# Will this change to a Trainium2 kernel pass its check?

The kernel runs 3 model parts in a row (gemma1b, dsv2, olmo1) on the 8 cores of one Trainium2 chip. It is written with Tile and Bass and kept as a source tree under src/, which a build step joins into one file. The check builds it, runs it in the instruction-level simulator with the race detector on, and compares the outputs with a reference. The source before the change passes.

## The change

~~~diff
--- a/src/dsv2/config.py
+++ b/src/dsv2/config.py
@@ -3,7 +3,6 @@
 SCALE = 0.093819419
 HIDDEN = [(128 * j, min(128, FF - 128 * j)) for j in range(6)]
 PAD = 128 * 6 - FF
-LAST = 64
 GROUPS = ((0, 48), (48, 80), (128, 128))
 def half(g):
     return divmod(GROUPS[g][0], 128)
--- a/src/dsv2/inputs.py
+++ b/src/dsv2/inputs.py
@@ -2,7 +2,7 @@
 from src.common.consts import Batch
 from src.common.kit import BF
 from src.common.stream import tiles
-from src.dsv2.config import FF, HIDDEN, LAST, PAD
+from src.dsv2.config import FF, HIDDEN, PAD
 def load_small(k):
     batch = Batch(k, k.pool, "dsv2_small")
     for name in ("cos", "sin"):
@@ -24,8 +24,10 @@
         k.m["d_pad"] = k.pool.done(k.nc.gpsimd.memset(k.sb[name][:, 16 * FF : 16 * FF + PAD], 0.0))
 def load_down(k, after):
     down, n = k.ins["dsv2_w_down"], HIDDEN[-1][1]
-    k.pool.wait(after, k.pool.last)
-    zeros = k.pool.done(k.nc.gpsimd.memset(k.sb["d_down"][32:LAST, 5, :], 0.0))
+    k.pool.wait(after)
+    for rows in (slice(32, 64), slice(64, 128)):
+        k.pool.wait(k.pool.last)
+        zeros = k.m["d_down zeros"] = k.pool.done(k.nc.gpsimd.memset(k.sb["d_down"][rows, 5, :], 0.0))
     for j in range(5):
         k.m.setdefault("d_down", []).append(k.stream.load(k.sb["d_down"][:, j : j + 1, :], tiles(down, j, j + 1), after))
     k.m["d_down"].append(k.stream.load(k.sb["d_down"][0:n, 5, :], down[640:684, :], zeros))
--- a/src/dsv2/mlp.py
+++ b/src/dsv2/mlp.py
@@ -1,6 +1,6 @@
 from src.common.kit import ACT, ALU
 from src.common.ops import act_copy, activate, copy, mm, tt
-from src.dsv2.config import FF, GROUPS, HIDDEN, LAST, half
+from src.dsv2.config import FF, GROUPS, HIDDEN, half
 def _product(k, g, j, w, bank):
     (_, n), (h, c0), h0 = GROUPS[g], half(g), HIDDEN[j][0]
     k.pe.wait(k.m["d_pad"], k.m[w], k.m["xg", h], k.banks.free[bank])
@@ -10,8 +10,9 @@
     return t
 def zero_rows(k):
     for g in range(3):
-        k.pool.wait(k.pool.last)
-        k.m["d_zeros"] = k.pool.done(k.nc.gpsimd.memset(k.sb[f"d_hid{g}"][32:LAST, 5, :], 0.0))
+        for rows in (slice(32, 64), slice(64, 128)):
+            k.pool.wait(k.pool.last)
+            k.m["d_zeros"] = k.pool.done(k.nc.gpsimd.memset(k.sb[f"d_hid{g}"][rows, 5, :], 0.0))
 def up_tile(k, g, j, banks):
     sb, (c0, n), size = k.sb, GROUPS[g], HIDDEN[j][1]
     for w, bank, out in (("d_gate", banks[0], sb["d_a"]), ("d_up", banks[1], sb[f"d_hid{g}"])):
@@ -35,8 +36,7 @@
     for s in range(4):
         m = 2 * (4 * quad + s) + i
         for j in range(6):
-            rows = slice(0, LAST if j == 5 else 128)
-            t = mm(k, y[:, s, :], sb["d_down"][rows, j, 128 * m : 128 * m + 128], sb[f"d_hid{g}"][rows, j, :], j == 0, j == 5, mark=j == 5)
+            t = mm(k, y[:, s, :], sb["d_down"][:, j, 128 * m : 128 * m + 128], sb[f"d_hid{g}"][:, j, :], j == 0, j == 5, mark=j == 5)
     lane = k.act if on_act else k.dve
     lane.wait(t)
     out = src[:, 4 * quad : 4 * quad + 4, i, :]
--- a/src/dsv2/out.py
+++ b/src/dsv2/out.py
@@ -31,7 +31,7 @@
         t = mm(k, k.banks.acc(bank, 128, 1), sb["x2_sq"][:, m, _cols(g)], sb["ones"][:, 0:1], m == 0, m == 1, mark=m == 1)
     k.dve.wait(t)
     a = k.banks.free[bank] = copy(k.dve, sb["xg_src"].bitcast(F32)[:, g, 128:129], k.banks.acc(bank, 128, 1))
-    before = [k.m["y0b", 2], k.m["y0_rows", 2].read] if g else []
+    before = [k.m["y0b", 2]] if g else []
     k.m["xg", g] = k.exchange.gather(sb[f"xg{g}"].bitcast(I32)[:], sb["xg_src"].bitcast(I32)[:, g, :], "R p c -> S p R c", after=[a, k.m["xg_src", g], *before])
 def token_scales(k, g, bank):
     sb = k.sb
--- a/src/olmo1/project.py
+++ b/src/olmo1/project.py
@@ -34,7 +34,7 @@
 def rotate(k, bank, qkv_bank):
     sb, dve = k.sb, k.dve
     qkv = k.banks.acc(qkv_bank, 128, 288).rearrange("p (t b) -> p t b", t=6)
-    dve.wait(k.m["o_qkv"], k.m["o_scale"])
+    dve.wait(k.m["o_qkv"], k.m["o_scale"], k.m["y0_rows", 2].read)
     a = tt(dve, sb["o_qk"][:], qkv[:, 0:4, :], over_tiles(sb["o_scale"][:], 4), ALU.mult)
     k.m["o_vT"] = k.banks.free[qkv_bank] = tt(dve, sb["o_vT"][:].rearrange("p (h b) -> p h b", h=2), qkv[:, 4:6, :], over_tiles(sb["o_scale"][:], 2), ALU.mult)
     k.pe.wait(a, k.m["o_rot"], k.banks.free[bank])
--- a/src/schedule.py
+++ b/src/schedule.py
@@ -69,7 +69,6 @@
     attend.softmax(k, (2, 3))
     qkv.values(k, 2)
     turn_x.own_x(k, 6)
-    inputs.load_down(k, 0, 2, k.pe.last)
     attend.turn_probs(k, 0, 4)
     attend.turn_probs(k, 1, 5)
     attend.mix(k, 7)
@@ -85,9 +84,9 @@
     act_tables.use(k, "gelu")
 def stream_for_dsv2(k):
     done = [k.m["x1", 2], k.m["y_attn"]]
-    d_inputs.load_tiles(k, "w_q", 4, 10, k.m["hT", 0])
-    inputs.load_down(k, 2, 7)
-    d_inputs.load_tiles(k, "w_q", 10, 16)
+    inputs.load_down(k, 0, 3, k.m["hT", 0])
+    inputs.load_down(k, 3, 7)
+    d_inputs.load_tiles(k, "w_q", 4, 16)
     d_inputs.load_tiles(k, "w_lift", 0, 4)
     d_inputs.load_tiles(k, "w_o", 0, 16)
     d_inputs.pad(k, done)
@@ -105,11 +104,12 @@
             fold.fold_tile(k, "wkv", i)
     for j in range(7):
         up(1, j)
-        if j > 1:
-            fold.fold_tile(k, "wq", 2 * j - 4), fold.fold_tile(k, "wq", min(2 * j - 3, 8))
-    gemma1b_down(k, 0, (4, 5, 6))
-    act_tables.use(k, "exp")
-    gemma1b_down(k, 1, (7, 4, 5))
+    act_tables.use(k, "exp")
+    for n, bank in enumerate((4, 5, 6, 7, 4, 5)):
+        mlp.down_part(k, n // 3, n % 3, bank, n % 3 == 1)
+        for i in {0: (0, 1), 1: (2, 3), 3: (4, 5), 4: (6, 7)}.get(n, ()):
+            fold.fold_tile(k, "wq", i)
+    fold.fold_tile(k, "wq", 8)
     fold.fold_lift(k)
     late(0), late(1), late(2)
     finish.start(k, 0, 7)
@@ -156,7 +156,6 @@
     project.latents(k, 1, 4)
     project.rotate_keys(k, 1, 3)
     queries(k, 1, (5, 6, 7))
-    finish.rows(k, 1, (0, 1))
     lift_half(k, 0, (4, 5, 2, 3))
     d_attend.scores(k, 0, 0, 6)
     d_attend.scores(k, 0, 1, 7)
@@ -178,7 +177,6 @@
     d_attend.turn_probs(k, 1, 1, 3)
     d_attend.mix(k, 1, 0, 6)
     d_attend.mix(k, 1, 1, 7)
-    finish.rows(k, 2, (0, 1))
     turn_keys(k, (2, 3), 1, 2, 3)
     d_out.w_o(k, 0, 4)
     d_out.residual(k, 0, 4)
@@ -190,15 +188,14 @@
     d_out.residual(k, 1, 5)
     turn_keys(k, (6, 7), 5)
     d_out.send(k, 1, 1)
-    turn_keys(k, (6, 7), 6, 7)
+    finish.rows(k, 1, (2, 3))
     o_project.prepare(k)
     d_mlp.zero_rows(k)
 def stream_for_olmo1(k):
     for i in range(3):
         for k0 in (0, 8):
             o_inputs.load_projection(k, i, k0, k0 + 8, ())
-    for part in (2, 3, 4):
-        o_inputs.load_values(k, part, k.m["keys read", part] if part < 4 else k.m["y0_rows", 2].read)
+    o_inputs.load_values(k, 2, k.m["keys read", 2])
 def dsv2_mlp_and_olmo1(k):
     up = lambda g, j: d_mlp.up_tile(k, g, j, UP[j % 2])
     def down(g, *quads, banks=(0, 1, 2, 3)):
@@ -211,13 +208,16 @@
     d_mlp.act(k, 0)
     up(1, 0)
     down(0, 0, 1, 2, 3, banks=(4, 5, 6, 7))
+    turn_keys(k, (4, 5), 6, 7)
+    o_inputs.load_values(k, 3, k.m["keys read", 3])
+    up(1, 1)
     turn_keys(k, (4, 5), 8, 9)
-    up(1, 1)
-    turn_keys(k, (4, 5), 10, 11)
     up(1, 2)
     d_mlp.finish(k, 0, 6)
     o_project.send(k)
+    finish.rows(k, 2, (4, 5))
     up(1, 3)
+    turn_keys(k, (6, 7), 10, 11)
     for part in (0, 1):
         o_inputs.load_values(k, part, k.m["keys read", part + 4])
     o_inputs.load_wo(k, k.m["y1b", 0])
@@ -233,6 +233,7 @@
         o_project.project(k, i, 5)
     o_project.token_scales(k, 4)
     down(1, 2, 3)
+    o_inputs.load_values(k, 4, k.m["y0_rows", 2].read)
     o_inputs.load_values(k, 5, k.m["d_y", 1].read)
     o_project.rotate(k, 4, 5)
     up(2, 1)
~~~

## Review

The diff moves load_down, finish.rows, turn_keys and load_values calls in src/schedule.py, so their new order on the engines must be seen against the old one. What stands around the hunks in lines 60 to 139: which loads, banks and turns surround the moved calls?

~~~text
$ cat -n src/schedule.py | sed -n '60,139p'
60	    qkv.turn_rotated(k, "k", 2, 0)
61	    qkv.rotate(k, "q", 1, 0)
62	    qkv.turn_rotated(k, "q", 0, 1)
63	    qkv.values(k, 1)
64	    qkv.project(k, "v", 2)
65	    inputs.load_up(k, "w_up", 6, 9, k.pe.last)
66	    attend.scores(k, 0, 2)
67	    qkv.turn_rotated(k, "q", 1, 0)
68	    attend.scores(k, 1, 3)
69	    attend.softmax(k, (2, 3))
70	    qkv.values(k, 2)
71	    turn_x.own_x(k, 6)
72	    inputs.load_down(k, 0, 2, k.pe.last)
73	    attend.turn_probs(k, 0, 4)
74	    attend.turn_probs(k, 1, 5)
75	    attend.mix(k, 7)
76	def gemma1b_out(k):
77	    consts.turn_gains(k, 6)
78	    fold.turn_tables(k, 7)
79	    warm(k, 8, 5)
80	    d_inputs.load_kv(k, [k.m["mix"], k.m["kr", "q", 1], k.m["xo"]])
81	    d_inputs.load_tiles(k, "w_q", 0, 4)
82	    out.w_o(k, 0)
83	    for g in range(3):
84	        out.residual(k, g, (1, 6, 7)[g], 0)
85	    act_tables.use(k, "gelu")
86	def stream_for_dsv2(k):
87	    done = [k.m["x1", 2], k.m["y_attn"]]
88	    d_inputs.load_tiles(k, "w_q", 4, 10, k.m["hT", 0])
89	    inputs.load_down(k, 2, 7)
90	    d_inputs.load_tiles(k, "w_q", 10, 16)
91	    d_inputs.load_tiles(k, "w_lift", 0, 4)
92	    d_inputs.load_tiles(k, "w_o", 0, 16)
93	    d_inputs.pad(k, done)
94	    d_inputs.load_up(k, "gate", 0, 4, done)
95	UP = ((0, 2), (1, 3))
96	def gemma1b_down(k, g, banks=(0, 1, 2)):
97	    for c in range(3):
98	        mlp.down_part(k, g, c, banks[c], c == 1)
99	def gemma1b_mlp(k):
100	    up = lambda g, j: mlp.up_tile(k, g, j, UP[j % 2])
101	    late = lambda j: mlp.late_tile(k, 2, j, UP[j % 2])
102	    for j in range(7):
103	        up(0, j)
104	        for i in {1: (0, 1), 2: (2, 3), 3: (4, 5), 4: (6, 7), 5: (8,)}.get(j, ()):
105	            fold.fold_tile(k, "wkv", i)
106	    for j in range(7):
107	        up(1, j)
108	        if j > 1:
109	            fold.fold_tile(k, "wq", 2 * j - 4), fold.fold_tile(k, "wq", min(2 * j - 3, 8))
110	    gemma1b_down(k, 0, (4, 5, 6))
111	    act_tables.use(k, "exp")
112	    gemma1b_down(k, 1, (7, 4, 5))
113	    fold.fold_lift(k)
114	    late(0), late(1), late(2)
115	    finish.start(k, 0, 7)
116	    late(3)
117	    finish.end(k, 0, 4)
118	    late(4)
119	    finish.send(k, 0, 5)
120	    finish.start(k, 1, 6)
121	    late(5)
122	    finish.end(k, 1, 7)
123	    late(6)
124	    finish.send(k, 1, 4)
125	    act_tables.use(k, "gelu")
126	    mlp.late_act(k, 2)
127	    act_tables.use(k, "exp")
128	def queries(k, g, banks):
129	    for part, bank in zip((2, 0, 1), banks):
130	        project.query_tile(k, g, part, bank)
131	    project.rotate_queries(k, g, banks[0])
132	def lift_half(k, g, banks):
133	    a, b, c, d = banks
134	    lift.latent_squares(k, g)
135	    lift.keys(k, g, 0, a)
136	    lift.keys(k, g, 1, b)
137	    lift.latent_scales(k, g, c)
138	    lift.values(k, g, d)
139	    lift.scale_keys(k, g, 0, a)
~~~

Lines 60 to 139 showed the loads and banks around the first hunks: fold tiles of wq now run after down parts with banks 4 to 7. Still from the hunks at 156 to 233 of src/schedule.py: in what order do turn_keys, finish.rows, load_values and project.send run?

~~~text
$ cat -n src/schedule.py | sed -n '140,219p'
140	    lift.scale_keys(k, g, 1, b)
141	def turn_keys(k, banks, *halves):
142	    for n in halves:
143	        o_keys.turn_half(k, n // 2, n % 2, banks[n % 2], n % 2 == 1)
144	def stream_for_mlp(k):
145	    for name, first in (("gate", 4), ("up", 0)):
146	        for k0 in range(first, 16, 4):
147	            d_inputs.load_up(k, name, k0, k0 + 4, k.m["yr", 0])
148	    d_inputs.load_down(k, k.m["folded"])
149	    k.m["kT free"] = k.m["up done", 2]
150	def dsv2_attention(k):
151	    project.latents(k, 0, 4)
152	    project.rotate_keys(k, 0, 3)
153	    queries(k, 0, (5, 6, 7))
154	    gemma1b_down(k, 2)
155	    finish.rows(k, 0, (3, 4))
156	    project.latents(k, 1, 4)
157	    project.rotate_keys(k, 1, 3)
158	    queries(k, 1, (5, 6, 7))
159	    finish.rows(k, 1, (0, 1))
160	    lift_half(k, 0, (4, 5, 2, 3))
161	    d_attend.scores(k, 0, 0, 6)
162	    d_attend.scores(k, 0, 1, 7)
163	    d_attend.softmax(k, 0, (6, 7))
164	    lift_half(k, 1, (4, 5, 0, 1))
165	    for chunk, free in ((0, k.m["query", 1, 1]), (1, k.m["query", 1, 1]), (2, [k.m["kn", 1, 1], k.m["d_v", 1]])):
166	        o_inputs.load_keys(k, chunk, free)
167	    d_attend.turn_probs(k, 0, 0, 2)
168	    d_attend.turn_probs(k, 0, 1, 3)
169	    d_attend.mix(k, 0, 0, 6)
170	    d_attend.mix(k, 0, 1, 7)
171	    d_attend.scores(k, 1, 0, 4)
172	    d_attend.scores(k, 1, 1, 5)
173	    d_attend.softmax(k, 1, (4, 5))
174	    turn_keys(k, (0, 1), 0)
175	    finish.start(k, 2, 0)
176	    finish.end(k, 2, 1)
177	    d_attend.turn_probs(k, 1, 0, 2)
178	    d_attend.turn_probs(k, 1, 1, 3)
179	    d_attend.mix(k, 1, 0, 6)
180	    d_attend.mix(k, 1, 1, 7)
181	    finish.rows(k, 2, (0, 1))
182	    turn_keys(k, (2, 3), 1, 2, 3)
183	    d_out.w_o(k, 0, 4)
184	    d_out.residual(k, 0, 4)
185	    turn_keys(k, (6, 7), 4)
186	    d_out.send(k, 0, 0)
187	    d_out.w_o(k, 1, 5)
188	    for chunk in (3, 4, 5):
189	        o_inputs.load_keys(k, chunk, k.m["d_out", 1] if chunk == 3 else k.m["keys read", chunk - 4])
190	    d_out.residual(k, 1, 5)
191	    turn_keys(k, (6, 7), 5)
192	    d_out.send(k, 1, 1)
193	    turn_keys(k, (6, 7), 6, 7)
194	    o_project.prepare(k)
195	    d_mlp.zero_rows(k)
196	def stream_for_olmo1(k):
197	    for i in range(3):
198	        for k0 in (0, 8):
199	            o_inputs.load_projection(k, i, k0, k0 + 8, ())
200	    for part in (2, 3, 4):
201	        o_inputs.load_values(k, part, k.m["keys read", part] if part < 4 else k.m["y0_rows", 2].read)
202	def dsv2_mlp_and_olmo1(k):
203	    up = lambda g, j: d_mlp.up_tile(k, g, j, UP[j % 2])
204	    def down(g, *quads, banks=(0, 1, 2, 3)):
205	        for n in quads:
206	            d_mlp.down(k, g, n // 2, n % 2, banks[n], n % 2 == 1)
207	    d_out.token_scales(k, 0, 5)
208	    act_tables.use(k, "silu")
209	    for j in range(6):
210	        up(0, j)
211	    d_mlp.act(k, 0)
212	    up(1, 0)
213	    down(0, 0, 1, 2, 3, banks=(4, 5, 6, 7))
214	    turn_keys(k, (4, 5), 8, 9)
215	    up(1, 1)
216	    turn_keys(k, (4, 5), 10, 11)
217	    up(1, 2)
218	    d_mlp.finish(k, 0, 6)
219	    o_project.send(k)
~~~

The diff adds a wait on y0_rows and moves load_values, whose waits use the name keys read. Following those names and the zeros and exchange names of the diff: which files set and read y0_rows, keys read, d_zeros, d_down zeros and y0b?

~~~text
$ grep -rnE 'y0_rows|y1_rows|keys read|d_zeros|d_down|y0b|_rows"|load_values|o_vals|o_values|def turn_keys|o_qk"|o_qkv|o_rot|o_scale"' src
src/olmo1/inputs.py:9:def load_values(k, part, after):
src/olmo1/project.py:6:    temp = sb.tiny("o_rot_t", [128, 128], F32)
src/olmo1/project.py:10:    k.m["o_rot"] = stt(dve, sb.tiny("o_rot", [128, 128], BF)[:], k.c["swap128"], k.g["sin"], temp[:], ALU.mult, ALU.add)
src/olmo1/project.py:27:            k.m["o_qkv"] = mm(k, out[:, part, :], k.sb["o_w"][:, j, 128 * part : 128 * part + 128], k.sb["o_cg"][:, j, :], j == 0, j == 15, mark=j == 15)
src/olmo1/project.py:30:    scale = sb.tiny("o_scale", [128, 48], F32)
src/olmo1/project.py:33:    k.m["o_scale"] = k.banks.free[bank] = rsqrt(k, scale[:], scale[:], var, 1.0, sb["eps"][:])
src/olmo1/project.py:37:    dve.wait(k.m["o_qkv"], k.m["o_scale"])
src/olmo1/project.py:38:    a = tt(dve, sb["o_qk"][:], qkv[:, 0:4, :], over_tiles(sb["o_scale"][:], 4), ALU.mult)
src/olmo1/project.py:39:    k.m["o_vT"] = k.banks.free[qkv_bank] = tt(dve, sb["o_vT"][:].rearrange("p (h b) -> p h b", h=2), qkv[:, 4:6, :], over_tiles(sb["o_scale"][:], 2), ALU.mult)
src/olmo1/project.py:40:    k.pe.wait(a, k.m["o_rot"], k.banks.free[bank])
src/olmo1/project.py:42:    t = mm(k, rot, sb["o_rot"][:], sb["o_qk"][:].rearrange("p a b -> p (a b)"), True, True, mark=True)
src/olmo1/plan.py:13:    at = row("D", 40960, ("o_e", [96, 128], F32), ("o_p", [96, 128], BF), ("o_pT", [128, 96], BF), ("o_qk", [128, 4, 48], BF),
src/olmo1/out.py:19:    k.m["y2_rows"] = k.exchange.gather(k.sb["y2_all"][:], tok[:], "R p c -> S p R c", after=[a])
src/olmo1/keys.py:8:    k.m["keys read", chunk] = t
src/main.py:22:    k.out_rows = [nc.dram_tensor(f"y0_rows{g}", [8, 16, 1152], BF, addr_space="Shared") for g in range(3)]
src/gemma1b/inputs.py:26:def load_down(k, k0, k1, after=()):
src/gemma1b/finish.py:16:    k.m["y0b", g] = k.m["norm free", g % 2] = tt(k.dve, y, sb[f"yg{g % 2}"][:], sb["x1"][:, :, own(g)], ALU.add)
src/gemma1b/finish.py:18:        k.m["y0 sq", g] = squares(k, y, k.m["y0b", g], sb[f"nsq{g % 2}"][:])
src/gemma1b/finish.py:26:                                      "R p f -> S p R f", after=[a, k.m["y0b", g]])
src/gemma1b/finish.py:29:    k.pe.wait(k.m["y0b", g])
src/gemma1b/finish.py:37:    k.m["y0_rows", g] = k.exchange.gather(k.out_rows[g][:, :, :], sb["y0_tok"][:], "R p f -> S R p f", after=done)
src/gemma1b/finish.py:38:    k.m["y0 read"] = k.m["y0_rows", g].read
src/schedule.py:72:    inputs.load_down(k, 0, 2, k.pe.last)
src/schedule.py:89:    inputs.load_down(k, 2, 7)
src/schedule.py:141:def turn_keys(k, banks, *halves):
src/schedule.py:148:    d_inputs.load_down(k, k.m["folded"])
src/schedule.py:189:        o_inputs.load_keys(k, chunk, k.m["d_out", 1] if chunk == 3 else k.m["keys read", chunk - 4])
src/schedule.py:201:        o_inputs.load_values(k, part, k.m["keys read", part] if part < 4 else k.m["y0_rows", 2].read)
src/schedule.py:222:        o_inputs.load_values(k, part, k.m["keys read", part + 4])
src/schedule.py:236:    o_inputs.load_values(k, 5, k.m["d_y", 1].read)
src/schedule.py:256:    for name, arrival in (("y0_rows0", k.m["y0_rows", 0]), ("y0_rows1", k.m["y0_rows", 1]), ("y0_rows2", k.m["y0_rows", 2]), ("y1_all0", k.m["y1_rows", 0])):
src/schedule.py:269:    k.finished.output(k.pool, "y2_all", k.m["y2_rows"])
src/schedule.py:270:    k.finished.output(k.pool, "y1_all1", k.m["y1_rows", 1])
src/dsv2/inputs.py:25:def load_down(k, after):
src/dsv2/inputs.py:28:    zeros = k.pool.done(k.nc.gpsimd.memset(k.sb["d_down"][32:LAST, 5, :], 0.0))
src/dsv2/inputs.py:30:        k.m.setdefault("d_down", []).append(k.stream.load(k.sb["d_down"][:, j : j + 1, :], tiles(down, j, j + 1), after))
src/dsv2/inputs.py:31:    k.m["d_down"].append(k.stream.load(k.sb["d_down"][0:n, 5, :], down[640:684, :], zeros))
src/dsv2/mlp.py:14:        k.m["d_zeros"] = k.pool.done(k.nc.gpsimd.memset(k.sb[f"d_hid{g}"][32:LAST, 5, :], 0.0))
src/dsv2/mlp.py:19:        k.dve.wait(t, k.m["r2", half(g)[0]], k.m.get("d_a free"), k.m["d_zeros"])
src/dsv2/mlp.py:34:    k.pe.wait(k.m["d_down"], k.m["d_hid", g], k.banks.free[bank])
(47 lines in all)
~~~

The grep found o_qk placed by a row call at line 13 of src/olmo1/plan.py, and one o_qk writer at src/olmo1/project.py:38, right after line 37, where the change adds a wait. From that line, which offsets do o_qk, the value tiles and the key tiles have?

~~~text
$ cat -n src/olmo1/plan.py | sed -n '1,40p'
1	from src.common.kit import BF, F32
2	def place(k):
3	    row = k.sb.row
4	    row("B", 0, ("o_kT", [128, 96, 128], BF), ("o_w", [128, 16, 768], BF))
5	    row("B", 24576 + 8192, ("y2_all", [48, 8, 256], BF))
6	    row("C", 0, ("o_keys", [128, 4, 16, 128], BF))
7	    at = row("C", 0, ("o_v0", [128, 64, 128], BF), ("y1T", [128, 8, 2, 48], BF), ("o_c", [128, 16, 48], BF), ("o_sq", [128, 16, 48], BF),
8	             ("o_mix", [128, 8, 2, 48], BF))
9	    assert at <= 22656
10	    row("D", 36864, ("o_v1", [128, 16, 128], BF))
11	    at = row("D", 46272, ("o_v2", [128, 16, 128], BF), ("o_wo", [128, 16, 256], BF))
12	    assert at == 58560
13	    at = row("D", 40960, ("o_e", [96, 128], F32), ("o_p", [96, 128], BF), ("o_pT", [128, 96], BF), ("o_qk", [128, 4, 48], BF),
14	             ("o_vT", [128, 96], F32), ("o_q", [128, 96], BF), ("o_qxk", [128, 96], F32))
15	    assert at <= 43712
16	    row("D", 25600, ("o_cg", [128, 16, 48], BF))
17	    row("D", 31232, ("o_s", [128, 96], F32))
~~~

The first grep of names showed no placement of y0_tok, d_hid or d_down: its pattern names neither y0_tok nor d_hid, and its listing stops short of the 47 lines. Following those names, where are all row and at placements of the tree, with their byte offsets, so that sharing of bytes can be worked out?

~~~text
$ grep -rnE 'row\(|at\("|\.place\(|\.at\(|\("[a-z0-9_]+", \[[0-9]+, |f"d_hid|y0_tok|yg[{0-9]' src
src/olmo1/project.py:6:    temp = sb.tiny("o_rot_t", [128, 128], F32)
src/olmo1/project.py:10:    k.m["o_rot"] = stt(dve, sb.tiny("o_rot", [128, 128], BF)[:], k.c["swap128"], k.g["sin"], temp[:], ALU.mult, ALU.add)
src/olmo1/project.py:11:    k.m["ones_f"] = k.pool.done(k.nc.gpsimd.memset(sb.tiny("ones_f", [128, 1], F32)[:], 1.0))
src/olmo1/project.py:30:    scale = sb.tiny("o_scale", [128, 48], F32)
src/olmo1/plan.py:4:    row("B", 0, ("o_kT", [128, 96, 128], BF), ("o_w", [128, 16, 768], BF))
src/olmo1/plan.py:5:    row("B", 24576 + 8192, ("y2_all", [48, 8, 256], BF))
src/olmo1/plan.py:6:    row("C", 0, ("o_keys", [128, 4, 16, 128], BF))
src/olmo1/plan.py:7:    at = row("C", 0, ("o_v0", [128, 64, 128], BF), ("y1T", [128, 8, 2, 48], BF), ("o_c", [128, 16, 48], BF), ("o_sq", [128, 16, 48], BF),
src/olmo1/plan.py:8:             ("o_mix", [128, 8, 2, 48], BF))
src/olmo1/plan.py:10:    row("D", 36864, ("o_v1", [128, 16, 128], BF))
src/olmo1/plan.py:11:    at = row("D", 46272, ("o_v2", [128, 16, 128], BF), ("o_wo", [128, 16, 256], BF))
src/olmo1/plan.py:13:    at = row("D", 40960, ("o_e", [96, 128], F32), ("o_p", [96, 128], BF), ("o_pT", [128, 96], BF), ("o_qk", [128, 4, 48], BF),
src/olmo1/plan.py:14:             ("o_vT", [128, 96], F32), ("o_q", [128, 96], BF), ("o_qxk", [128, 96], F32))
src/olmo1/plan.py:16:    row("D", 25600, ("o_cg", [128, 16, 48], BF))
src/olmo1/plan.py:17:    row("D", 31232, ("o_s", [128, 96], F32))
src/olmo1/out.py:9:    y2 = sb.tiny("y2b", [128, 2, 48], BF)
src/olmo1/out.py:13:    tok = k.sb.tiny("y2_tok", [48, 256], BF)
src/main.py:19:    gemma_plan.place(k)
src/main.py:20:    dsv2_plan.place(k)
src/main.py:21:    olmo1_plan.place(k)
src/main.py:30:    nc.sync.dma_start(out=outs[1][0:128, :], in_=row("y1_all0"))
src/main.py:31:    nc.sync.dma_start(out=outs[2][:, :], in_=row("y2_all"))
src/main.py:32:    nc.sync.dma_start(out=outs[1][128:256, :], in_=row("y1_all1"))
src/gemma1b/turn_x.py:21:        sb.tiny("x_ssq", [128, 3], F32)
src/gemma1b/plan.py:6:    row("A", 0, ("x_tok", [128, 3, 1152], BF), ("xT", [128, 9, 384], BF), ("w_k", [128, 9, 256], BF), ("w_v", [128, 9, 256], BF),
src/gemma1b/plan.py:7:        ("w_q", [128, 9, 256], BF), ("w_o", [128, 8, 1152], BF))
src/gemma1b/plan.py:8:    row("B", 0, ("w_gate", [128, KT * FF + PAD], BF), ("w_up", [128, KT * FF + PAD], BF), ("w_down", [128, 7, 1152], BF))
src/gemma1b/plan.py:9:    row("C", 22656, ("junk", [128, 3, 1152], BF), ("x48", [48, 1152], BF))
src/gemma1b/plan.py:10:    at = row("D", 0, ("mask", [128, 2, 384], BF), ("cos", [128, 3, 128], BF), ("sin", [128, 3, 128], BF), ("head_gains", [1, 512], BF),
src/gemma1b/plan.py:11:             ("ck", [128, 3, 256], F32), ("sk", [128, 3, 256], F32), ("cq", [128, 2, 256], F32), ("sq", [128, 2, 256], F32),
src/gemma1b/plan.py:12:             ("kT", [128, 2, 384], BF), ("qT", [128, 2, 192], BF), ("v", [128, 3, 256], BF), ("t1", [128, 2, 256], F32),
src/gemma1b/plan.py:13:             ("t2", [128, 2, 256], F32), ("kr", [128, 2, 256], BF), ("prob", [128, 2, 384], F32), ("probn", [128, 2, 384], BF),
src/gemma1b/plan.py:15:    at = row("D", at, ("mix_src", [128, 8, 2, 24], BF), ("mix", [128, 8, 2, 24], BF), ("cos_q", [128, 2, 128], BF), ("sin_q", [128, 2, 128], BF))
src/gemma1b/plan.py:17:    at = row("D", 32768, ("xo", [128, KT, OWN], BF), ("x1", [128, KT, OWN], F32))
src/gemma1b/plan.py:19:        at = row("D", at, (f"nsq{slot}", [128, KT, EACH], BF), (f"yg{slot}", [128, KT, EACH], F32), (f"x1g{slot}", [128, KT, EACH], F32))
src/gemma1b/plan.py:21:        at = row("D", at, (f"h_src{g}", [128, KT, EACH], BF), (f"yr_src{g}", [128, KT + 2, EACH], BF))
src/gemma1b/plan.py:22:    at = row("D", at, ("y0_tok", [16, 1152], BF))
src/gemma1b/plan.py:25:        row("D", BLOCK * g, (f"hT{g}", [128, 8, KT, EACH], BF), (f"hid{g}", [128, 7, 128], BF), (f"y_src{g}", [128, 8, KT, EACH], BF),
src/gemma1b/plan.py:27:    row("D", BLOCK * 2 + 2304 + 1792, ("gate2", [128, 7, 128], BF))
src/gemma1b/plan.py:28:    row("D", BLOCK * GROUPS, ("act1", [128, 2, 128], BF))
(81 lines in all)
~~~

The grep placed load_values at line 9 of src/olmo1/inputs.py, and the diff moves its calls for parts 3 and 4. What does load_values write, and on which waits do load_keys, load_projection and load_wo stand?

~~~text
$ cat -n src/olmo1/inputs.py | sed -n '1,30p'
1	from src.common.stream import tiles
2	from src.olmo1.config import CHUNK, PLACES
3	def load_keys(k, chunk, after):
4	    h, b = divmod(CHUNK * chunk, 48)
5	    k.m["keys", chunk] = k.stream.load(k.sb["o_keys"][:, chunk % PLACES], k.ins["olmo1_k_past"][b : b + CHUNK, h, :, :].rearrange("b s e -> s b e"), after)
6	def load_projection(k, i, k0, k1, after):
7	    out, name = k.sb["o_w"][:, k0:k1, 256 * i : 256 * i + 256], "qkv"[i]
8	    k.m.setdefault(("o_w", i), []).append(k.stream.load(out, tiles(k.ins[f"olmo1_w_{name}"], k0, k1), after))
9	def load_values(k, part, after):
10	    h, b = divmod(CHUNK * part, 48)
11	    out = k.sb["o_v0"][:, CHUNK * part : CHUNK * part + CHUNK, :] if part < 4 else k.sb[f"o_v{part - 3}"][:]
12	    k.m.setdefault("o_v", []).append(k.stream.load(out, k.ins["olmo1_v_past"][b : b + CHUNK, h, :, :].rearrange("b s e -> s b e"), after))
13	def load_wo(k, after):
14	    k.m["o_wo"] = k.stream.load(k.sb["o_wo"][:], tiles(k.ins["olmo1_w_o"], 0, 16), after)
~~~

The plan lines placed parts 0 to 3 of the values on the key places in region C, with o_v1 at D 36864 and o_qk at D 41920 (40960 plus 512, 256 and 192). Open hazards: y0_tok under o_qk, o_v1 or the xg tiles; y0b overwritten before a late finish.rows; key places; exchange order; PE banks; zeroed rows. From the name y0_tok: what do finish.start, end and rows read and write?

~~~text
$ cat -n src/gemma1b/finish.py | sed -n '1,45p'
1	from src.common.kit import ALU, F32, I32
2	from src.common.norms import squares, token_scale
3	from src.common.ops import act_copy, tt, turn
4	from src.gemma1b.config import EACH, KT
5	from src.gemma1b.mlp import total
6	from src.gemma1b.out import norm_end, norm_start, own
7	def start(k, g, bank):
8	    y, ready = total(k, g, bank)
9	    k.banks.free[bank] = norm_start(k, g, y, ready, k.g["g_m2"])
10	def y0_of(k, g):
11	    return k.sb[f"yr_src{g}"][:, 0:9, :]
12	def end(k, g, bank):
13	    sb, y = k.sb, y0_of(k, g)
14	    a = norm_end(k, g, bank)
15	    k.dve.wait(a)
16	    k.m["y0b", g] = k.m["norm free", g % 2] = tt(k.dve, y, sb[f"yg{g % 2}"][:], sb["x1"][:, :, own(g)], ALU.add)
17	    if g < 2:
18	        k.m["y0 sq", g] = squares(k, y, k.m["y0b", g], sb[f"nsq{g % 2}"][:])
19	def send(k, g, bank):
20	    sb, src = k.sb, k.sb[f"yr_src{g}"]
21	    ones = [sb["twos"][:] if kt < 7 else sb["ones"][:] for kt in range(KT)]
22	    ready = [k.m["y0 sq", g], k.m["twos"]]
23	    scale = src.bitcast(F32)[:].rearrange("p a b -> p (a b)")[:, 72:88]
24	    a = k.m["norm free", g % 2] = token_scale(k, sb[f"nsq{g % 2}"][:], ready, scale, 2048, bank, ones)
25	    k.m["yr", g] = k.exchange.gather(sb[f"yr{g}"].bitcast(I32)[:].rearrange("p r a b -> p r (a b)"), src.bitcast(I32)[:].rearrange("p a b -> p (a b)"),
26	                                      "R p f -> S p R f", after=[a, k.m["y0b", g]])
27	def rows(k, g, banks):
28	    sb, done, before = k.sb, [], k.m.get("y0 read")
29	    k.pe.wait(k.m["y0b", g])
30	    for b, k0, k1 in ((banks[0], 0, 5), (banks[1], 5, 9)):
31	        k.pe.wait(k.banks.free[b])
32	        for kt in range(k0, k1):
33	            t = turn(k, k.banks.turn(b, EACH, 128, 128 * (kt - k0)), y0_of(k, g)[:, kt, :], k.c["ident"], mark=kt == k1 - 1)
34	        k.act.wait(t, before)
35	        e = k.banks.free[b] = act_copy(k, sb["y0_tok"][:, 128 * k0 : 128 * k1], k.banks.turn(b, EACH, 128 * (k1 - k0)))
36	        done.append(e)
37	    k.m["y0_rows", g] = k.exchange.gather(k.out_rows[g][:, :, :], sb["y0_tok"][:], "R p f -> S R p f", after=done)
38	    k.m["y0 read"] = k.m["y0_rows", g].read
~~~

Following the row calls of the two plan files that were printed, and the tile names xg1, d_down and d_hid of the diff: at which regions and offsets does the dsv2 plan lay its tiles?

~~~text
$ grep -rnE . src/dsv2/plan.py
1:from src.common.kit import BF, F32
2:from src.dsv2.config import FF, GROUPS, PAD
3:def place(k):
4:    row = k.sb.row
5:    row("C", 0, ("d_wq", [128, 9, 384], BF), ("d_wkv", [128, 9, 192], BF), ("d_lift", [128, 4, 512], BF), ("d_wo", [128, 16, 256], BF),
6:        ("d_down", [128, 6, 2048], BF))
7:    row("C", 27264, ("d_wq_raw", [128, 16, 384], BF), ("d_wkv_raw", [128, 16, 192], BF))
8:    row("A", 0, ("d_gate", [128, 16 * FF + PAD], BF), ("d_up", [128, 16 * FF + PAD], BF))
9:    at = row("D", 43712, *((f"yr{h}", [128, 8, 11, 16], BF) for h in (0, 1)),
10:             *((f"kvT{h}", [128, 512], BF) for h in (0, 1)), *((f"kv_src{h}", [128, 64], BF) for h in (0, 1)),
11:             *((f"k_raw{h}", [128, 128], BF) for h in (0, 1)))
12:    at = row("D", at, ("qn", [128, 2, 256], BF), ("q_raw", [128, 256], BF), ("q_rot", [128, 256], BF), ("d_t1", [128, 128], F32),
13:        ("d_t2", [128, 128], F32), ("d_cosT", [128, 256], BF), ("d_sinT", [128, 256], BF), ("d_mix_src", [128, 2, 128], BF),
14:        ("k_rot", [128, 256], BF), ("kn", [128, 2, 256], BF), ("fold", [128, 384], F32))
15:    assert k.sb.at["fold"] == 58304 and at <= 60096
16:    row("D", 60096, ("x2", [128, 2, 256], F32))
17:    row("D", 0, ("lat_sq0", [128, 4, 128], BF), ("lat_r0", [128, 128], F32), ("d_prob0", [128, 2, 128], F32), ("d_probn0", [128, 2, 128], BF),
18:        ("d_probT0", [128, 2, 128], BF), ("d_v", [128, 2, 256], BF), ("d_mix0", [128, 8, 2, 128], BF))
19:    row("D", 8704, ("lat_sq1", [128, 4, 128], BF), ("lat_r1", [128, 128], F32), ("d_probn1", [128, 2, 256], BF), ("d_probT1", [128, 2, 256], BF))
20:    row("D", 13312, ("d_mix1", [128, 8, 2, 128], BF))
21:    row("D", 17408, ("xg1", [128, 8, 258], BF), ("d_prob1", [128, 2, 256], F32))
22:    row("D", 27136, ("xg0", [128, 8, 258], BF), ("xg_src", [128, 2, 258], BF))
23:    row("D", 12288, ("x2_sq", [128, 2, 256], BF))
24:    row("D", 0, ("r2", [128, 256], F32), ("d_a", [128, 6, 128], BF))
25:    row("D", 3584, ("y1_tok", [128, 2, 256], BF), *((f"d_hid{g}", [128, 6, n], BF) for g, (_, n) in enumerate(GROUPS)), ("y1b", [128, 2, 256], BF))
26:    row("D", 8704, *((f"d_y_src{g}", [128, 8, 2, n], BF) for g, (_, n) in enumerate(GROUPS)))
27:    for g, place_ in enumerate((58560, 43712, 32768)):
28:        row("D", place_, (f"d_y_dst{g}", [128, 8, 2, GROUPS[g][1]], BF))
29:    row("B", 24576, ("y1_all0", [128, 8, 256], BF), ("y1_all1", [128, 8, 256], BF))
~~~

The order after line 219 is unread. From the hunks at 211 to 236 of src/schedule.py: where do down parts, rotate, up parts and the value loads stand after o_project.send, and where is stream_for_olmo1 called?

~~~text
$ cat -n src/schedule.py | sed -n '219,298p'
219	    o_project.send(k)
220	    up(1, 3)
221	    for part in (0, 1):
222	        o_inputs.load_values(k, part, k.m["keys read", part + 4])
223	    o_inputs.load_wo(k, k.m["y1b", 0])
224	    up(1, 4)
225	    up(1, 5)
226	    d_mlp.act(k, 1)
227	    act_tables.use(k, "exp")
228	    o_project.center(k, 4)
229	    d_out.token_scales(k, 1, 5)
230	    up(2, 0)
231	    down(1, 0, 1)
232	    for i in range(3):
233	        o_project.project(k, i, 5)
234	    o_project.token_scales(k, 4)
235	    down(1, 2, 3)
236	    o_inputs.load_values(k, 5, k.m["d_y", 1].read)
237	    o_project.rotate(k, 4, 5)
238	    up(2, 1)
239	    o_attend.scores(k, 0, 96, 4)
240	    up(2, 2)
241	    o_attend.turn_scores(k, 4, 5, 6)
242	    up(2, 3)
243	    o_attend.softmax(k, 5, 6)
244	    d_mlp.finish(k, 1, 7)
245	    rows.rows(k, 0, 7)
246	    up(2, 4)
247	    o_attend.turn_probs(k, 5, 6)
248	    o_attend.mix(k, 0, 96, 4)
249	    up(2, 5)
250	    act_tables.use(k, "silu")
251	    d_mlp.act(k, 2)
252	    o_out.w_o(k, 4)
253	    down(2, 0)
254	    o_out.rows(k, 5)
255	    down(2, 1, 2, 3)
256	    for name, arrival in (("y0_rows0", k.m["y0_rows", 0]), ("y0_rows1", k.m["y0_rows", 1]), ("y0_rows2", k.m["y0_rows", 2]), ("y1_all0", k.m["y1_rows", 0])):
257	        k.finished.output(k.sp, name, arrival)
258	    d_mlp.finish(k, 2, 6)
259	    rows.rows(k, 1, 5)
260	def run(k):
261	    gemma1b_attention(k)
262	    gemma1b_out(k)
263	    stream_for_dsv2(k)
264	    gemma1b_mlp(k)
265	    stream_for_mlp(k)
266	    dsv2_attention(k)
267	    stream_for_olmo1(k)
268	    dsv2_mlp_and_olmo1(k)
269	    k.finished.output(k.pool, "y2_all", k.m["y2_rows"])
270	    k.finished.output(k.pool, "y1_all1", k.m["y1_rows", 1])
271	    k.pool.wait(k.exchange.all_read)
272	    k.finished.end()
~~~

Finish lines 27 to 38 read yr_src and write y0_tok under the act wait for y0 read; with o_v1 and o_qk both waiting for y0_rows 2 read, those bytes seem covered if read means the whole send. The diff drops that read from the xg 1 gather. Following exchange.gather: how are semaphores and read counted in src/common/exchange.py?

~~~text
$ grep -rnE 'class |def |sem|\.read|wait|% |queue|dma' src/common/exchange.py
4:class Exchange:
5:    def __init__(self, k):
8:    def _send(self, after, out, in_, **word):
10:        pool.wait(after)
12:        arrived, read = self.k.tc.alloc_semaphore(f"arrived{n}"), self.k.tc.alloc_semaphore(f"read{n}")
13:        trigger = pool.eng.remote_dma_broadcast_einops(out, in_, remote_sem=arrived, local_sem=read, **word)
14:        mark = Mark(arrived, trigger.ins.remote_sem_inc())
15:        mark.read = Mark(read, pool.eng.remote_dma_broadcast_local_sem_inc)
16:        mark.ready = after
17:        self.all_read.append(mark.read)
19:    def prime(self):
25:    def gather(self, out, in_, word, after=()):
27:    def scatter(self, out, in_, word, after=()):
~~~

Each send in src/common/exchange.py allocates its own arrived and read semaphores (line 12), so the reordered gathers cannot reach one another's counts, and the pool waits stand at line 10. From the diff's hunks in src/dsv2/mlp.py: which rows of d_hid and d_a at j 5 do up_tile, act and down write and read once the full 128 rows are multiplied?

~~~text
$ cat -n src/dsv2/mlp.py | sed -n '4,60p'
4	def _product(k, g, j, w, bank):
5	    (_, n), (h, c0), h0 = GROUPS[g], half(g), HIDDEN[j][0]
6	    k.pe.wait(k.m["d_pad"], k.m[w], k.m["xg", h], k.banks.free[bank])
7	    for kt in range(16):
8	        t = mm(k, k.banks.acc(bank, 128, n), k.sb[w][:, FF * kt + h0 : FF * kt + h0 + 128], k.sb[f"xg{h}"][:, kt // 2, 128 * (kt % 2) + c0 : 128 * (kt % 2) + c0 + n],
9	               kt == 0, kt == 15, mark=kt == 15)
10	    return t
11	def zero_rows(k):
12	    for g in range(3):
13	        k.pool.wait(k.pool.last)
14	        k.m["d_zeros"] = k.pool.done(k.nc.gpsimd.memset(k.sb[f"d_hid{g}"][32:LAST, 5, :], 0.0))
15	def up_tile(k, g, j, banks):
16	    sb, (c0, n), size = k.sb, GROUPS[g], HIDDEN[j][1]
17	    for w, bank, out in (("d_gate", banks[0], sb["d_a"]), ("d_up", banks[1], sb[f"d_hid{g}"])):
18	        t = _product(k, g, j, w, bank)
19	        k.dve.wait(t, k.m["r2", half(g)[0]], k.m.get("d_a free"), k.m["d_zeros"])
20	        k.m["d_ab", g] = k.banks.free[bank] = tt(k.dve, out[0:size, j, 0:n], k.banks.acc(bank, size, n), sb["r2"][0:size, c0 : c0 + n], ALU.mult)
21	def act(k, g):
22	    sb, n, size = k.sb, GROUPS[g][1], HIDDEN[-1][1]
23	    parts = ((slice(0, 128), slice(0, 5)), (slice(0, size), slice(5, 6)))
24	    k.act.wait(k.m["d_ab", g])
25	    for rows, tiles in parts:
26	        s = activate(k, sb["d_a"][rows, tiles, 0:n], sb["d_a"][rows, tiles, 0:n], ACT.Silu)
27	    k.dve.wait(s)
28	    for rows, tiles in parts:
29	        hid = sb[f"d_hid{g}"][rows, tiles, :]
30	        k.m["d_hid", g] = k.m["d_a free"] = tt(k.dve, hid, sb["d_a"][rows, tiles, 0:n], hid, ALU.mult)
31	def down(k, g, i, quad, bank, on_act):
32	    sb, n, src = k.sb, GROUPS[g][1], k.sb[f"d_y_src{g}"]
33	    y = k.banks.acc(bank, 128, 4 * n).rearrange("p (s t) -> p s t", s=4)
34	    k.pe.wait(k.m["d_down"], k.m["d_hid", g], k.banks.free[bank])
35	    for s in range(4):
36	        m = 2 * (4 * quad + s) + i
37	        for j in range(6):
38	            rows = slice(0, LAST if j == 5 else 128)
39	            t = mm(k, y[:, s, :], sb["d_down"][rows, j, 128 * m : 128 * m + 128], sb[f"d_hid{g}"][rows, j, :], j == 0, j == 5, mark=j == 5)
40	    lane = k.act if on_act else k.dve
41	    lane.wait(t)
42	    out = src[:, 4 * quad : 4 * quad + 4, i, :]
43	    e = k.banks.free[bank] = act_copy(k, out, y) if on_act else copy(k.dve, out, y)
44	    k.m["d_y part", g, i, quad] = e
45	    if i and quad:
46	        parts = [k.m["d_y part", g, a, b] for a in (0, 1) for b in (0, 1)]
47	        k.m["d_y", g] = k.exchange.scatter(sb[f"d_y_dst{g}"][:], src[:], "R p S i t -> S p R i t", after=parts)
48	def finish(k, g, bank):
49	    sb, (c0, n) = k.sb, GROUPS[g]
50	    y = k.banks.acc(bank, 128, 2 * n)
51	    k.pe.wait(k.m["d_y", g], k.banks.free[bank])
52	    for r in range(8):
53	        t = mm(k, y, k.c["ident"], sb[f"d_y_dst{g}"][:, r, :, :], r == 0, r == 7, mark=r == 7)
54	    k.dve.wait(t)
55	    cols, y = slice(c0, c0 + n), y.rearrange("p (i t) -> p i t", i=2)
56	    k.m["y1b", g] = k.banks.free[bank] = tt(k.dve, sb["y1b"][:, :, cols], y, sb["x2"][:, :, cols], ALU.add)
~~~

D_down at j 5 lies at C 43136 to 47232, by the row of the dsv2 plan, over d_wkv_raw (C 39552 to 45696); d_down as a whole, from C 22656, also overlaps d_wq_raw (C 27264 to 39552), and load_down waits for folded. From that name and from the moved fold_tile and turn_keys: where are folded and the key reads set?

~~~text
$ grep -rnE '"folded"|_raw"?\]|def fold_|def load\(|k\.m\["keys|last_wait|self\.(queue|lanes|engines|sems?|slots)|kT free|def load_tiles|f"d_\{|fold_last|"fold"|"fold |def turn_half|queues|_raw\[|o_keys"\]|\["w_down"|def wait' src
src/olmo1/inputs.py:5:    k.m["keys", chunk] = k.stream.load(k.sb["o_keys"][:, chunk % PLACES], k.ins["olmo1_k_past"][b : b + CHUNK, h, :, :].rearrange("b s e -> s b e"), after)
src/olmo1/keys.py:3:def turn_half(k, chunk, part, bank, on_act):
src/olmo1/keys.py:5:    k.pe.wait(k.m["keys", chunk], k.banks.free[bank])
src/olmo1/keys.py:7:        t = turn(k, k.banks.turn(bank, 128, 128, 128 * i), sb["o_keys"][:, chunk % PLACES, 8 * part + i, :], k.c["ident"], mark=i == 7)
src/olmo1/keys.py:8:    k.m["keys read", chunk] = t
src/olmo1/keys.py:12:    lane.wait(t, k.m["kT free"])
src/gemma1b/inputs.py:29:        k.m.setdefault("w_down", []).append(k.stream.load(k.sb["w_down"][:, k0:full, :], tiles(down, k0, full), after))
src/gemma1b/inputs.py:31:        k.m.setdefault("w_down", []).append(k.stream.load(k.sb["w_down"][0:n, 6, :], down[768:864, :], after))
src/gemma1b/mlp.py:42:    pe.wait(k.m["w_down"], k.banks.free[bank])
src/gemma1b/mlp.py:46:            t = mm(k, k.banks.acc(bank, 128, 128, 128 * (m - 3 * c)), sb["w_down"][0:size, j, 128 * m : 128 * m + 128], sb[f"hid{g}"][0:size, j, :],
src/schedule.py:148:    d_inputs.load_down(k, k.m["folded"])
src/schedule.py:149:    k.m["kT free"] = k.m["up done", 2]
src/schedule.py:189:        o_inputs.load_keys(k, chunk, k.m["d_out", 1] if chunk == 3 else k.m["keys read", chunk - 4])
src/schedule.py:201:        o_inputs.load_values(k, part, k.m["keys read", part] if part < 4 else k.m["y0_rows", 2].read)
src/schedule.py:222:        o_inputs.load_values(k, part, k.m["keys read", part + 4])
src/common/finished.py:3:        self.k, self.sem = k, k.tc.alloc_semaphore("finished")
src/common/finished.py:4:        self.lanes = (k.pe, k.act, k.dve, k.pool, k.sp)
src/common/finished.py:11:        for lane in self.lanes:
src/common/finished.py:12:            lane.eng.nop().then_inc(self.sem, 1)
src/common/finished.py:17:        return {(self.landed[n], 1): [t[:]] for n, t in outputs.items()} | {(self.sem, len(self.lanes)): rest}
src/common/stream.py:8:    def load(self, out, in_, after=()):
src/common/lanes.py:3:        self.sem, self.value = sem, value
src/common/lanes.py:7:        self.sem = tc.alloc_semaphore(f"lane_{name}")
src/common/lanes.py:10:        inst.then_inc(self.sem, 1)
src/common/lanes.py:12:        self.last = Mark(self.sem, self.count)
src/common/lanes.py:14:    def wait(self, *marks):
src/common/consts.py:26:        self.lane, self.sem, self.count = lane, k.tc.alloc_semaphore(name), 0
src/common/consts.py:27:    def load(self, out, in_):
src/common/consts.py:28:        self.lane.eng.dma_start(out=out, in_=in_).then_inc(self.sem, 16)
src/common/consts.py:31:        return Mark(self.sem, self.count)
src/common/consts.py:60:    raw, at = k.sb["gains_raw"], 0
src/dsv2/inputs.py:9:        batch.load(k.sb.tiny(f"d_{name}", [128, 2, 32], BF)[:], k.ins[f"dsv2_{name}"].rearrange("(i p) c -> p i c", p=128))
src/dsv2/inputs.py:12:    kv, raw = tiles(k.ins["dsv2_w_kv"], 0, 16), k.sb["d_wkv_raw"]
src/dsv2/inputs.py:13:    k.m["d_wkv_raw"] = [k.stream.load(raw[:, :, 0:128], kv[:, :, bass.ds((k.sp_pid // 2) * 128, 128)], after),
src/dsv2/inputs.py:15:def load_tiles(k, name, k0, k1, after=()):
src/dsv2/inputs.py:19:    out = k.sb[f"d_{name}"][:, FF * k0 : FF * k1].rearrange("p (k c) -> p k c", c=FF)
src/dsv2/inputs.py:20:    k.m.setdefault(f"d_{name}", []).append(k.stream.load(out, tiles(k.ins[f"dsv2_w_{name}"], k0, k1), after))
src/dsv2/project.py:31:    out = sb["q_raw"][:, _cols(g)] if part == 2 else sb["qn"][:, part, _cols(g)]
src/dsv2/project.py:49:    k.m["q_rot", g] = _rotate(k, k.sb["q_rot"][:, _cols(g)], k.sb["q_raw"][:, _cols(g)], k.m["query", g, 2], bank, g, k.c["swap64"])
src/dsv2/plan.py:14:        ("k_rot", [128, 256], BF), ("kn", [128, 2, 256], BF), ("fold", [128, 384], F32))
(51 lines in all)
~~~

The lines showed that act stops at row 44 of tile 5 (mlp.py:22-30), so the added zero rows are not multiplied by unwritten d_a rows, and keys read is a PE mark (keys.py:8). They did not show where folded is set. Does the changed kernel pass the check with that hazard open?

## Verdict

1. The change delays finish.rows 1 and 2, key turns and value loads, moves wq folds, drops a read from xg 1's waits, and multiplies 128 rows of tile 5.
2. y0_tok and yr_src: rows reads yr_src and writes y0_tok after the previous read (finish.py:28-38). o_v1 (D 36864) still waits for y0_rows 2 read. o_qk (D 41920) was covered by xg 1's wait, and is now by the new DVE wait at project.py:37; o_vT follows on DVE.
3. xg1 (D 17408) carries its own semaphores (exchange.py:12) and does not read y0_tok. Its y0b 2 wait stays.
4. Key places: part 3 lies on place 3 (plan.py:6-7, inputs.py:5, 11) and is loaded after halves 6 and 7; parts 0 and 1 after halves 8 to 11, by PE marks.
5. Zero rows: both memsets are chained on pool, d_zeros is waited at mlp.py:19, and the d_down load waits for the second. act omits rows 44 on. d_mix0, likely under d_hid, is likely read before send 1's pool wait.
6. Banks: rows, up_tile and down wait for banks.free. Turns wait at keys.py:5.
7. Open: where folded is set was not read. d_down overlaps the raw wq tiles, and fold 8 is now late, yet it still precedes fold_lift. A race there is the weightiest risk, but unlikely.

Forecast: passes.

## The check

~~~text
tile_stack_gemma1b_dsv2_olmo1.py: 42 modules, 1577 lines
Relative error of output 0 in the simulator: 4.993e-03
Relative error of output 1 in the simulator: 6.618e-03
Relative error of output 2 in the simulator: 7.546e-03
1 passed
~~~

## What the pass rests on

The check passed, so the open hazard about folded did not fire. The most exposed bytes are those shared by y0_tok, which finish.py:37 sends, and o_qk at D 41920, which project.py:38 writes. Does removing the new DVE wait alone leave the send of y0_tok unordered with that write?

The DVE wait for y0_rows 2 read at src/olmo1/project.py:37 orders the read of y0_tok by the third rows gather before the tt into o_qk, whose bytes at D 41920 lie likely inside y0_tok. The dropped wait in the xg 1 gather used to give that order. The later wait in load_values 4 holds the load stream, and the arrival marks of y0_rows are read at the end. Without the wait nothing printed orders the DVE write after the gather's read, so the run should end in a data race.

~~~diff
--- a/src/olmo1/project.py
+++ b/src/olmo1/project.py
@@ -34,7 +34,7 @@
 def rotate(k, bank, qkv_bank):
     sb, dve = k.sb, k.dve
     qkv = k.banks.acc(qkv_bank, 128, 288).rearrange("p (t b) -> p t b", t=6)
-    dve.wait(k.m["o_qkv"], k.m["o_scale"], k.m["y0_rows", 2].read)
+    dve.wait(k.m["o_qkv"], k.m["o_scale"])
     a = tt(dve, sb["o_qk"][:], qkv[:, 0:4, :], over_tiles(sb["o_scale"][:], 4), ALU.mult)
     k.m["o_vT"] = k.banks.free[qkv_bank] = tt(dve, sb["o_vT"][:].rearrange("p (h b) -> p h b", h=2), qkv[:, 4:6, :], over_tiles(sb["o_scale"][:], 2), ALU.mult)
     k.pe.wait(a, k.m["o_rot"], k.banks.free[bank])
~~~

A data race: the race detector should raise RaceCondition on a DVE write of o_qk (project.py:38) against the read of y0_tok by the remote broadcast of finish.rows 2.

~~~text
tile_stack_gemma1b_dsv2_olmo1.py: 42 modules, 1577 lines
E   concourse.bass_interp.WorkerRaceCondition: Worker process crashed during simulation: 1 (exit code 1), 2 (exit code 1), 3 (exit code 1), 4 (exit code 1), 5 (exit code 1), 6 (exit code 1), 7 (exit code 1), 8 (exit code 1)
E   Worker 1 raised bass_rust.RaceCondition: Single-core race (core 0)
E   WRITE(timed_kernel/o_qk_231) without proper synchronization with prior op READ(timed_kernel/y0_tok_140) that updates read20 to 16, but this WRITE only waited on read20 >= 0. The prior op reads the source of core 0's remote-DMA group 20: 4 of 8 directions arrived; core 0 semaphore 168: arrival value 4, this WRITE is ordered after 0; core 7 semaphore 168: arrival value 8, this WRITE is ordered after 0; core 4 semaphore 168: arrival value 8, this WRITE is ordered after 0; core 3 semaphore 168: arrival value 8, this WRITE is ordered after 0 (semaphore values counted in increments since the start of the program).
E   Prior Instruction I-3103 :  PL RemoteDMABroadcastHostgenTriggerAnt wait:S[lane_act]>=124 out=[dt.bfloat16@y0_rows2_set:[[1, 1], [1, 147456]]] in=[dt.bfloat16@timed_kernel/y0_tok_140_set:[[1152, 16], [1, 1152]]] contiguous_bytes=2304 remote_sem=168 remote_sem_name=arrived20 local_sem_update=SyncUpdate(sync_type='semaphore', id=169, ant_name='read20', update_mode='sem-add-imm', update_value=16, update_reg=None) src_stride_d=0 src_stride_i=262144 src_stride_j=0 dst_stride_s=36864 dst_stride_i=2304 dst_stride_j=0 dim_i=16 dim_j=1 dst_shared=True cce=0 cce_dtype=0 replica_group_size=8 port_peer_only=False  layer=timed_kernel
E   Current Instruction I-3568 : DVE TensorTensor wait:S[lane_act]>=133 out=[dt.bfloat16@timed_kernel/o_qk_231_set:[[192, 128], [1, 192]]] in=[dt.float32@bank5_set:[[512, 128], [1, 192]], dt.float32@timed_kernel/o_scale_3484_set:[[48, 128], [0, 4], [1, 48]]] op=AluOpType.mult  update:S[lane_dve]++1 layer=timed_kernel
E   Prior READ AP: PhysicalAccessPattern(ap=[[1152, 16], [1, 1152]], offset=0, dtype=dt.bfloat16, dynamic_ap_info=None, memref='timed_kernel/y0_tok_140', memsetref='timed_kernel/y0_tok_140_set', shape_register=None, bass_ap=None)
E   Current WRITE AP: PhysicalAccessPattern(ap=[[192, 128], [1, 192]], offset=0, dtype=dt.bfloat16, dynamic_ap_info=None, memref='timed_kernel/o_qk_231', memsetref='timed_kernel/o_qk_231_set', shape_register=None, bass_ap=None)
E   Shadow view of prior READ:1142
E   Shadow view of current WRITE:2102
E   Prior Instruction Traceback:
E     File "test_sim_stack_gemma1b_dsv2_olmo1.py", line 1161, in test_tile_stack_gemma1b_dsv2_olmo1
E       _rtest()
E     File "test_sim_stack_gemma1b_dsv2_olmo1.py", line 867, in test_tile_stack_gemma1b_dsv2_olmo1
E       _ret = tile_stack_gemma1b_dsv2_olmo1_kernel(tc, ins, outs)
E     File "src/main.py:25, in tile_stack_gemma1b_dsv2_olmo1_kernel
E       schedule__run(k)
E     File "src/schedule.py:269, in schedule__run
E       schedule__dsv2_mlp_and_olmo1(k)
E     File "src/schedule.py:218, in schedule__dsv2_mlp_and_olmo1
E       gemma1b_finish__rows(k, 2, (4, 5))
E     File "src/gemma1b/finish.py:37, in gemma1b_finish__rows
E       k.m["y0_rows", g] = k.exchange.gather(k.out_rows[g][:, :, :], sb["y0_tok"][:], "R p f -> S R p f", after=done)
E     File "src/common/exchange.py:26, in gather
E       return self._send(after, out, in_, repeat=word)
E     File "src/common/exchange.py:13, in _send
E       trigger = pool.eng.remote_dma_broadcast_einops(out, in_, remote_sem=arrived, local_sem=read, **word)
E     File "concourse/bass.py", line 830, in remote_dma_broadcast_einops
E   Current Instruction Traceback:
E     File "test_sim_stack_gemma1b_dsv2_olmo1.py", line 1161, in test_tile_stack_gemma1b_dsv2_olmo1
E       _rtest()
E     File "test_sim_stack_gemma1b_dsv2_olmo1.py", line 867, in test_tile_stack_gemma1b_dsv2_olmo1
E       _ret = tile_stack_gemma1b_dsv2_olmo1_kernel(tc, ins, outs)
E     File "src/main.py:25, in tile_stack_gemma1b_dsv2_olmo1_kernel
E       schedule__run(k)
E     File "src/schedule.py:269, in schedule__run
E       schedule__dsv2_mlp_and_olmo1(k)
E     File "src/schedule.py:238, in schedule__dsv2_mlp_and_olmo1
E       olmo1_project__rotate(k, 4, 5)
E     File "src/olmo1/project.py:38, in olmo1_project__rotate
...
E     File "src/common/ops.py:14, in common_ops__tt
E       return lane.done(lane.eng.tensor_tensor(out=out, in0=a, in1=b, op=op))
E   caused by RuntimeError: in instruction I-3568: OpDebugInfo(OpDebugInfoData { op_name: None, tensorizer_id: None, filename: Some("tile_stack_gemma1b_dsv2_olmo1.py"), lineno: Some(291), bass_funcname: Some("common_ops__tt"), kernel_name: Some("test_tile_stack_gemma1b_dsv2_olmo1:timed_kernel"), 
E   (The other workers' errors are in this exception's `raised`, and on stderr.)
1 failed
~~~

## Why

The change sends y0_tok for group 2 only after o_project.send and drops y0_rows 2 read from the waits of the xg 1 gather. The new DVE wait for that mark in rotate (src/olmo1/project.py:37) orders the o_qk write at line 38 after the send's read of y0_tok. With only that wait removed, all 8 workers crashed, and worker 1 raised RaceCondition: the o_qk write was ordered only after read20 >= 0, while the send's read of y0_tok raises read20 to 16. The runs do not isolate the longer zeroing, the later key turns and value loads, or the moved wq folds. In these runs, reusing y0_tok's bytes for o_qk held with the write ordered after the send's read mark and failed without that order.

Read before the verdict: src/schedule.py:60-139, src/schedule.py:140-219, src/olmo1/plan.py:1-40, src/olmo1/inputs.py:1-30, src/gemma1b/finish.py:1-45, src/schedule.py:219-298, src/dsv2/mlp.py:4-60.
